# Will this change to a Trainium2 kernel pass its check?

The kernel runs 3 model parts in a row (whispe, codegen350, persimmon) on the 8 cores of one Trainium2 chip. It is written with Tile and Bass and kept as a source tree under src/, which a build step joins into one file. The check builds it, runs it in the instruction-level simulator with the race detector on, and compares the outputs with a reference. The source before the change passes.

## The change

~~~diff
--- a/src/codegen350/ffn.py
+++ b/src/codegen350/ffn.py
@@ -5,13 +5,12 @@
 from src.common.stream import landed
 NUMBER = {(0, 0): 12, (1, 0): 14, (1, 1): 16, (0, 1): 18}
 GELUS = {0: (14, 20), 1: (16, 18)}
-def up(K, b, pair):
-    mem = K.mem
+def up(K, b, pair, tiles=(0, 1)):
     if (b, pair) == (0, 0):
         for j in range(4):
             K.pe.wait_ge(*landed(K, load(f"wu{j}")))
-    for e in range(2):
-        ffn.up(K, NUMBER[b, pair] + e, 2 * pair + e, mem.wu2, CHUNKS, lambda c: quadnorm.gathered(K, b, c))
+    for e in tiles:
+        ffn.up(K, NUMBER[b, pair] + e, 2 * pair + e, K.mem.wu2, CHUNKS, lambda c: quadnorm.gathered(K, b, c))
 def gelu(K, b, pair):
     K.act.wait_ge(K.sem.dn, 12)
     for e in range(2):
@@ -43,6 +42,8 @@
     S, mem, i = K.sem, K.mem, ROUND[b]
     if (n, T) == (0, 0):
         K.pe.wait_ge(S.mg, i + 1)
+    if (i, n, T) == (3, 1, 0):
+        K.pe.wait_ge(S.ex, 24)
     hidden, mixed_rows = terms(K, b)
     ffn.down(K, i, n, T, mixed_rows if n == 0 else hidden + mixed_rows, start=n > 0)
     sent = [((S.sent_p0, 64), (S.sent_p1, 32))[b]] if n == 0 else []
@@ -50,7 +51,4 @@
 def deal(K, b, n):
     S, mem, i, half = K.sem, K.mem, ROUND[b], slice(512 * n, 512 * n + 512)
     ffn.deal(K, i, n, mem.pe[:, b, :, half], mem.part[:, b, :, half], S.r_p[i][n], (S.sent_p0, S.sent_p1)[b])
-def wait_pieces(K):
-    K.pe.wait_ge(K.sem.ea, 8)
-    K.pe.wait_ge(K.sem.ev, 8)
 
--- a/src/common/attention.py
+++ b/src/common/attention.py
@@ -12,13 +12,12 @@
         return min(2 * b + 2, self.keys // 128) if self.causal else self.keys // 128
     def first(self, b, k):
         return max(0, 128 * k - 256 * b) if self.causal else 0
-def score_half(K, A, r, b, T, banks=None):
+def score_half(K, A, r, b, T, banks=None, after=None):
     S, m, banks = K.sem, K.mem, banks or A.score_banks
     q0 = 256 * b + 128 * T
     top = q0 + 128 if A.causal else A.keys
     out = [m.bank(banks[h], 2 if A.keys > 512 else 1) for h in range(2)]
-    if banks == A.score_banks:
-        K.pe.wait_ge(S.mx, 4 * r + 2 * T)
+    K.pe.wait_ge(S.mx, 4 * r + 2 * T if after is None else after)
     spans = [(k, min(top, k + 512)) for k in range(0, top, 512)]
     for k0, k1 in spans:
         for h in range(2):
@@ -30,14 +29,16 @@
         for h in range(2):
             K.pe.matmul(out[h][:, q0:top], lhsT=m.ident[:], rhs=m.mask_qk[:], start=False, stop=True).then_inc(S.sc, 1)
     K.dve.wait_ge(S.sc, 4 * r + 2 * T + 2)
-    n = banks[1] - banks[0]
-    both = m.bank(banks[0], 2 * n).rearrange("q (h k) -> q h k", h=2)[:, :, 0:top]
+    width = 1024 if A.keys > 512 else 512
+    step = (banks[1] - banks[0]) * 512 // width
+    first = banks[0] * 512 // width
+    both = m.psum[:].rearrange("q (x k) -> q x k", k=width)[:, first : first + step + 1 : step, 0:top]
     K.dve.tensor_reduce(out=m.mcol[:, r % 2, T::2], in_=both, axis=AX.X, op=ALU.max, negate=True).then_inc(S.mx, 2)
 def maxima_row(K, A, r, b, bank=None):
     S, m, n = K.sem, K.mem, A.piece0[r]
-    out = m.bank(bank or 4 + n % 2).bitcast(BF)[64:65, 0:512]
+    out = m.bank(4 + n % 2 if bank is None else bank).bitcast(BF)[64:65, 0:512]
     K.pe.wait_ge(S.mx, 4 * r + 4)
-    if n >= 2 and not bank:
+    if n >= 2 and bank is None:
         K.pe.wait_ge(S.ex, n - 1)
     for i in range(4):
         ins = K.pe.transpose(out[:, 128 * i : 128 * i + 128], m.mcol[:, r % 2, i : i + 1], m.ident[:])
--- a/src/persimmon/loads.py
+++ b/src/persimmon/loads.py
@@ -1,7 +1,7 @@
 from src.common.exchange import HERE
 from src.common.kit import row
 FREE = 10
-BEHIND = (("r_mix0", 2), ("r_mix1", 2), ("r_h0", 2), ("r_h1", 2), ("r_h2", 2), ("r_p01", 2), ("r_h3", 2), ("r_h4", 8))
+BEHIND = (("r_mix0", 3), ("r_mix1", 3), ("r_h4", 16))
 def loads(K):
     S, m, w = K.sem, K.mem, lambda n: K.ins["persimmon_" + n]
     wu = w("w_up").rearrange("(f j p u) n -> p (f j) u n", f=2, j=4, u=2)
--- a/src/schedule.py
+++ b/src/schedule.py
@@ -58,7 +58,7 @@
     attention.score_half(K, A, 0, 0, 0)
     K.pe.wait_ge(K.sem.qe, 9)
     consts.warm(K, 8, 4)
-    attention.score_half(K, A, 0, 0, 1, banks=(4, 6))
+    attention.score_half(K, A, 0, 0, 1, banks=(4, 6), after=0)
     attention.maxima_row(K, A, 0, 0)
     attention.score_half(K, A, 1, 1, 0)
     vectors.later_vectors(K)
@@ -85,39 +85,39 @@
                 if b == 0:
                     K.pe.wait_ge(K.sem.colv, 2)
                 attention.maxima_row(K, A, b + 1, b + 1, bank=7)
-            if b == 2 and k == 0:
-                quadnorm.combine(K, 0)
-                oproj.finish(K, 0)
-            if b == 2 and k == 3:
-                quadnorm.turn(K, 0, 0)
-            if b and k == 4:
-                oproj.turn(K, b - 1)
-            if b and k == 5:
-                oproj.project(K, b - 1)
+            if (b, k) == (2, 2):
+                oproj.turn(K, 0)
+            if (b, k) == (2, 3):
+                oproj.project(K, 0)
         attention.values(K, A, b, b, 4)
         attention.values(K, A, b, b, 5)
         if b == 0:
             exchange.wait_hello(K)
         oproj.deal_mix(K, b)
+def whispe_ffn(K):
+    quadnorm.combine(K, 0)
+    oproj.finish(K, 0)
+    oproj.turn(K, 1)
+    quadnorm.turn(K, 0, 0)
+    oproj.project(K, 1)
     quadnorm.combine(K, 1)
-    consts.warm(K, 16, 0)
-def whispe_ffn(K):
+    oproj.finish(K, 1)
+    consts.warm(K, 12, 0)
     for m in range(4):
         ffn1.up(K, 0, m)
         if m == 1:
-            oproj.finish(K, 1)
+            quadnorm.turn(K, 1, 1)
+            oproj.turn(K, 2)
         if m == 2:
-            quadnorm.turn(K, 1, 1)
-    oproj.turn(K, 2)
+            oproj.project(K, 2)
     ffn1.down_first(K, 0)
-    oproj.project(K, 2)
+    quadnorm.combine(K, 2)
+    oproj.finish(K, 2)
     pieces1(K, 0)
     deal1(K, 0)
-    quadnorm.combine(K, 2)
-    oproj.finish(K, 2)
     for m in range(4):
         ffn1.up(K, 1, m)
-        if m == 1:
+        if m == 0:
             quadnorm.turn(K, 2, 2)
     ffn1.down_first(K, 1)
     pieces1(K, 1)
@@ -144,52 +144,66 @@
         ffn1.deal(K, b, n)
 def codegen(K):
     A = second.HEADS
-    heads2(K, 0)
+    qkv2.project(K, 0)
+    qkv2.take(K, 0)
     quadnorm.turn(K, 4, 1)
+    qkv2.rotate(K, 0)
+    qkv2.turn_values(K, 0)
+    ffn2.up(K, 0, 0)
+    ffn2.gelu(K, 0, 0)
+    K.pool.wait_ge(*quadnorm.arrived(K, 4))
     deal1(K, 2)
+    heads2(K, 1)
     out1.send(K, 0)
     out1.send(K, 1)
-    ffn2.up(K, 0, 0)
-    ffn2.gelu(K, 0, 0)
-    heads2(K, 1)
     for pair in range(2):
         ffn2.up(K, 1, pair)
         ffn2.gelu(K, 1, pair)
     K.act.preload_act_table_set("exp_and_others")
     qkv2.wait_heads(K)
     attention.score_half(K, A, 3, 1, 0)
-    ffn2.up(K, 0, 1)
+    ffn2.up(K, 0, 1, tiles=(0,))
     attention.score_half(K, A, 3, 1, 1)
+    ffn2.up(K, 0, 1, tiles=(1,))
+    attention.maxima_row(K, A, 3, 1)
     out1.add(K, 2)
-    attention.maxima_row(K, A, 3, 1)
-    for k in range(4):
-        attention.piece(K, A, 3, 1, k)
-        if k:
-            attention.values(K, A, 3, 1, k - 1)
+    attention.piece(K, A, 3, 1, 0)
+    attention.piece(K, A, 3, 1, 1)
+    K.pe.wait_ge(K.sem.ge, 18)
+    K.pe.wait_ge(K.sem.yq, 3)
+    attention.score_half(K, A, 4, 0, 0, banks=(0, 6))
+    attention.piece(K, A, 3, 1, 2)
+    attention.values(K, A, 3, 1, 0)
+    attention.piece(K, A, 3, 1, 3)
+    attention.values(K, A, 3, 1, 1)
+    attention.score_half(K, A, 4, 0, 1, banks=(0, 6))
+    attention.values(K, A, 3, 1, 2)
     attention.values(K, A, 3, 1, 3)
     ffn2.mixed(K, 1)
+    attention.maxima_row(K, A, 4, 0, bank=0)
     ffn2.down_first(K, 1)
+    attention.piece(K, A, 4, 0, 0)
+    attention.piece(K, A, 4, 0, 1)
     ffn2.turn_mix(K, 1)
     pieces2(K, 1)
     out1.send(K, 2)
-    ffn2.wait_pieces(K)
-    attention.score_half(K, A, 4, 0, 0)
-    attention.score_half(K, A, 4, 0, 1)
-    attention.maxima_row(K, A, 4, 0)
-    out2.add(K, 1)
-    norm3.read(K)
-    attention.piece(K, A, 4, 0, 0)
-    attention.piece(K, A, 4, 0, 1)
-    quadnorm.combine(K, 5)
-    norm3.finish(K)
     attention.values(K, A, 4, 0, 0)
     attention.values(K, A, 4, 0, 1)
     ffn2.mixed(K, 0)
-    quadnorm.turn(K, 5, 2)
-    ffn2.turn_mix(K, 0)
     ffn2.gelu(K, 0, 1)
     ffn2.down_first(K, 0)
-    pieces2(K, 0)
+    ffn2.turn_mix(K, 0)
+    out2.add(K, 1)
+    norm3.read(K)
+    for T in range(2):
+        ffn2.down(K, 0, 0, T)
+    quadnorm.combine(K, 5)
+    norm3.finish(K)
+    ffn2.down(K, 0, 1, 0)
+    quadnorm.turn(K, 5, 2)
+    ffn2.down(K, 0, 1, 1)
+    for n in range(2):
+        ffn2.deal(K, 0, n)
     out2.send(K, 1)
 def heads2(K, b):
     qkv2.project(K, b)
~~~

## Review

The diff reorders src/schedule.py, moves PSUM banks for the score halves, drops wait_pieces and changes load gating in BEHIND. What does the schedule look like before the change, around the reordered functions?

~~~text
$ cat -n src/schedule.py | sed -n '1,80p'
1	from src.codegen350 import config as second
2	from src.codegen350 import ffn as ffn2
3	from src.codegen350 import loads as loads2
4	from src.codegen350 import norm as norm2
5	from src.codegen350 import out as out2
6	from src.codegen350 import qkv as qkv2
7	from src.codegen350 import tables
8	from src.common import attention, consts, exchange, quadnorm, stream, vectors
9	from src.common.exchange import SENT, SHARED
10	from src.persimmon import config as third
11	from src.persimmon import ffn as ffn3
12	from src.persimmon import loads as loads3
13	from src.persimmon import norm as norm3
14	from src.persimmon import out as out3
15	from src.whispe import config as first
16	from src.whispe import ffn as ffn1
17	from src.whispe import loads as loads1
18	from src.whispe import norm_in, oproj, qkv
19	from src.whispe import out as out1
20	def prelude(K):
21	    consts.vectors(K)
22	    consts.units(K)
23	    consts.masks(K)
24	    consts.first_columns(K)
25	def whispe_heads(K):
26	    A = first.HEADS
27	    K.act.preload_act_table_set("exp_and_others")
28	    vectors.quad_tables(K)
29	    consts.warm(K, 36, 6)
30	    K.pe.wait_ge(K.sem.tq4, 2)
31	    stats(K, 0)
32	    for i in (0, 1):
33	        norm_in.normalize(K, i)
34	        norm_in.turn(K, i)
35	    consts.warm(K, 12, 6)
36	    stats(K, 1)
37	    norm_in.gain(K, 0)
38	    for i in (2, 3):
39	        norm_in.normalize(K, i)
40	        norm_in.turn(K, i)
41	    stats(K, 2)
42	    qkv.project(K, 0)
43	    norm_in.gain(K, 1)
44	    keep(K, 0)
45	    for i in (4, 5):
46	        norm_in.normalize(K, i)
47	        norm_in.turn(K, i)
48	    qkv.project(K, 1)
49	    norm_in.gain(K, 2)
50	    keep(K, 1)
51	    qkv.project(K, 2)
52	    keep(K, 2)
53	    exchange.hello(K)
54	    tables.widen(K)
55	    K.pe.wait_ge(K.sem.hev, 20)
56	    K.pe.wait_ge(K.sem.hevv, 4)
57	    K.pe.wait_ge(K.sem.qe, 8)
58	    attention.score_half(K, A, 0, 0, 0)
59	    K.pe.wait_ge(K.sem.qe, 9)
60	    consts.warm(K, 8, 4)
61	    attention.score_half(K, A, 0, 0, 1, banks=(4, 6))
62	    attention.maxima_row(K, A, 0, 0)
63	    attention.score_half(K, A, 1, 1, 0)
64	    vectors.later_vectors(K)
65	    tables.turn(K)
66	    K.pe.wait_ge(K.sem.aug, 12)
67	def stats(K, b):
68	    for i in (2 * b, 2 * b + 1):
69	        norm_in.stats(K, i)
70	def keep(K, b):
71	    for x in range(3):
72	        qkv.keep(K, b, x)
73	def whispe_rounds(K):
74	    A = first.HEADS
75	    ahead = {(0, 1): (1, 1), (0, 4): (2, 0), (1, 1): (2, 1)}
76	    for b in range(3):
77	        for k in range(6):
78	            attention.piece(K, A, b, b, k)
79	            if k >= 2:
80	                attention.values(K, A, b, b, k - 2)
~~~

What does the schedule hold in lines 81 to 160 before the change, with the rest of whispe_rounds and whispe_ffn?

~~~text
$ cat -n src/schedule.py | sed -n '81,160p'
81	            if (b, k) in ahead:
82	                r, T = ahead[b, k]
83	                attention.score_half(K, A, r, r, T)
84	            if (b, k) in ((0, 5), (1, 3)):
85	                if b == 0:
86	                    K.pe.wait_ge(K.sem.colv, 2)
87	                attention.maxima_row(K, A, b + 1, b + 1, bank=7)
88	            if b == 2 and k == 0:
89	                quadnorm.combine(K, 0)
90	                oproj.finish(K, 0)
91	            if b == 2 and k == 3:
92	                quadnorm.turn(K, 0, 0)
93	            if b and k == 4:
94	                oproj.turn(K, b - 1)
95	            if b and k == 5:
96	                oproj.project(K, b - 1)
97	        attention.values(K, A, b, b, 4)
98	        attention.values(K, A, b, b, 5)
99	        if b == 0:
100	            exchange.wait_hello(K)
101	        oproj.deal_mix(K, b)
102	    quadnorm.combine(K, 1)
103	    consts.warm(K, 16, 0)
104	def whispe_ffn(K):
105	    for m in range(4):
106	        ffn1.up(K, 0, m)
107	        if m == 1:
108	            oproj.finish(K, 1)
109	        if m == 2:
110	            quadnorm.turn(K, 1, 1)
111	    oproj.turn(K, 2)
112	    ffn1.down_first(K, 0)
113	    oproj.project(K, 2)
114	    pieces1(K, 0)
115	    deal1(K, 0)
116	    quadnorm.combine(K, 2)
117	    oproj.finish(K, 2)
118	    for m in range(4):
119	        ffn1.up(K, 1, m)
120	        if m == 1:
121	            quadnorm.turn(K, 2, 2)
122	    ffn1.down_first(K, 1)
123	    pieces1(K, 1)
124	    deal1(K, 1)
125	    out1.add(K, 0)
126	    norm2.read(K, 0)
127	    for m in range(4):
128	        ffn1.up(K, 2, m)
129	        if m == 1:
130	            quadnorm.combine(K, 3)
131	            norm2.finish(K, 0)
132	    ffn1.down_first(K, 2)
133	    quadnorm.turn(K, 3, 0)
134	    out1.add(K, 1)
135	    norm2.read(K, 1)
136	    pieces1(K, 2)
137	    quadnorm.combine(K, 4)
138	    norm2.finish(K, 1)
139	def pieces1(K, b):
140	    for n, T in ffn1.PIECES:
141	        ffn1.down(K, b, n, T)
142	def deal1(K, b):
143	    for n in range(2):
144	        ffn1.deal(K, b, n)
145	def codegen(K):
146	    A = second.HEADS
147	    heads2(K, 0)
148	    quadnorm.turn(K, 4, 1)
149	    deal1(K, 2)
150	    out1.send(K, 0)
151	    out1.send(K, 1)
152	    ffn2.up(K, 0, 0)
153	    ffn2.gelu(K, 0, 0)
154	    heads2(K, 1)
155	    for pair in range(2):
156	        ffn2.up(K, 1, pair)
157	        ffn2.gelu(K, 1, pair)
158	    K.act.preload_act_table_set("exp_and_others")
159	    qkv2.wait_heads(K)
160	    attention.score_half(K, A, 3, 1, 0)
~~~

The diff calls attention.score_half with new banks 0 and 6 for round 4. What does src/common/attention.py do, with its semaphores and banks?

~~~text
$ cat -n src/common/attention.py | sed -n '1,80p'
1	from dataclasses import dataclass
2	from src.common.kit import ACT, ALU, AX, BF, block, heads
3	SCALE = 0.125
4	@dataclass(frozen=True)
5	class Attention:
6	    keys: int
7	    causal: bool
8	    piece0: dict
9	    score_banks: tuple
10	    mix_bank: int
11	    def chunks(self, b):
12	        return min(2 * b + 2, self.keys // 128) if self.causal else self.keys // 128
13	    def first(self, b, k):
14	        return max(0, 128 * k - 256 * b) if self.causal else 0
15	def score_half(K, A, r, b, T, banks=None):
16	    S, m, banks = K.sem, K.mem, banks or A.score_banks
17	    q0 = 256 * b + 128 * T
18	    top = q0 + 128 if A.causal else A.keys
19	    out = [m.bank(banks[h], 2 if A.keys > 512 else 1) for h in range(2)]
20	    if banks == A.score_banks:
21	        K.pe.wait_ge(S.mx, 4 * r + 2 * T)
22	    spans = [(k, min(top, k + 512)) for k in range(0, top, 512)]
23	    for k0, k1 in spans:
24	        for h in range(2):
25	            last = not A.causal and k1 == top
26	            ins = K.pe.matmul(out[h][:, k0:k1], lhsT=m.qn[heads(h), q0 : q0 + 128], rhs=m.kn[heads(h), k0:k1], start=True, stop=not A.causal or k1 < top)
27	            if last:
28	                ins.then_inc(S.sc, 1)
29	    if A.causal:
30	        for h in range(2):
31	            K.pe.matmul(out[h][:, q0:top], lhsT=m.ident[:], rhs=m.mask_qk[:], start=False, stop=True).then_inc(S.sc, 1)
32	    K.dve.wait_ge(S.sc, 4 * r + 2 * T + 2)
33	    n = banks[1] - banks[0]
34	    both = m.bank(banks[0], 2 * n).rearrange("q (h k) -> q h k", h=2)[:, :, 0:top]
35	    K.dve.tensor_reduce(out=m.mcol[:, r % 2, T::2], in_=both, axis=AX.X, op=ALU.max, negate=True).then_inc(S.mx, 2)
36	def maxima_row(K, A, r, b, bank=None):
37	    S, m, n = K.sem, K.mem, A.piece0[r]
38	    out = m.bank(bank or 4 + n % 2).bitcast(BF)[64:65, 0:512]
39	    K.pe.wait_ge(S.mx, 4 * r + 4)
40	    if n >= 2 and not bank:
41	        K.pe.wait_ge(S.ex, n - 1)
42	    for i in range(4):
43	        ins = K.pe.transpose(out[:, 128 * i : 128 * i + 128], m.mcol[:, r % 2, i : i + 1], m.ident[:])
44	    ins.then_inc(S.mr, 1)
45	    K.act.wait_ge(S.mr, r + 1)
46	    K.act.copy(out=m.qa[64:65, :, block(b)], in_=out.rearrange("o (h q) -> o h q", h=2)).then_inc(S.mq, 1)
47	def piece(K, A, r, b, k):
48	    S, m, n, f = K.sem, K.mem, A.piece0[r] + k, A.first(b, k)
49	    bank = m.bank(4 + n % 2)
50	    if k == 0:
51	        K.pe.wait_ge(S.mq, r + 1)
52	    if n >= 2:
53	        K.pe.wait_ge(S.ex, n - 1)
54	    diagonal = A.causal and 128 * k >= 256 * b
55	    K.pe.matmul(bank[:, 0:256], lhsT=m.ident[:], rhs=m.qn[:, 0:256], start=True, stop=True)
56	    for h in range(2):
57	        at = 256 * h + f
58	        ins = K.pe.matmul(bank[:, at : 256 * h + 256], lhsT=m.ka[:, h, 128 * k : 128 * k + 128], rhs=m.qa[:, h, 256 * b + f : 256 * b + 256], start=True, stop=not diagonal)
59	        if diagonal:
60	            ins = K.pe.matmul(bank[:, at : at + 128], lhsT=m.ident[:], rhs=m.mask_kq[:], start=False, stop=True)
61	    ins.then_inc(S.s2, 1)
62	    K.act.wait_ge(S.s2, n + 1)
63	    if n >= 4:
64	        K.act.wait_ge(S.av, n - 3)
65	    both = bank.rearrange("k (h q) -> k h q", h=2)
66	    K.act.activation(out=m.pT[:, n % 4, :, f:256], in_=both[:, :, f:256], func=ACT.Exp, scale=SCALE).then_inc(S.ex, 1)
67	def values(K, A, r, b, k):
68	    S, m, n = K.sem, K.mem, A.piece0[r] + k
69	    bank = m.bank(A.mix_bank)
70	    K.pe.wait_ge(S.ex, n + 1)
71	    if k == 0 and r:
72	        K.pe.wait_ge(S.mix, r)
73	        if r == 4:
74	            K.pe.wait_ge(S.mg, 4)
75	    for T in range(2):
76	        if A.causal and 128 * k >= 256 * b + 128 * (T + 1):
77	            continue
78	        for h in range(2):
79	            ins = K.pe.matmul(
80	                bank[:, 65 * (2 * T + h) : 65 * (2 * T + h) + 65], lhsT=m.pT[:, n % 4, h, 128 * T : 128 * T + 128], rhs=m.v[:, k, h, :],
~~~

The diff removes wait_pieces and adds an ex wait in the down step of src/codegen350/ffn.py. What does the whole file hold before the change?

~~~text
$ cat -n src/codegen350/ffn.py | sed -n '1,60p'
1	from src.codegen350.config import CHUNKS, HEADS, ROUND, load
2	from src.common import ffn, quadnorm
3	from src.common.attention import mix
4	from src.common.kit import BF, halves_first
5	from src.common.stream import landed
6	NUMBER = {(0, 0): 12, (1, 0): 14, (1, 1): 16, (0, 1): 18}
7	GELUS = {0: (14, 20), 1: (16, 18)}
8	def up(K, b, pair):
9	    mem = K.mem
10	    if (b, pair) == (0, 0):
11	        for j in range(4):
12	            K.pe.wait_ge(*landed(K, load(f"wu{j}")))
13	    for e in range(2):
14	        ffn.up(K, NUMBER[b, pair] + e, 2 * pair + e, mem.wu2, CHUNKS, lambda c: quadnorm.gathered(K, b, c))
15	def gelu(K, b, pair):
16	    K.act.wait_ge(K.sem.dn, 12)
17	    for e in range(2):
18	        m = 2 * pair + e
19	        ffn.gelu(K, NUMBER[b, pair] + e, K.mem.colb[:, 2 + e, 2 + pair : 3 + pair], K.mem.hid[:, b, m, :])
20	def turn_mix(K, b):
21	    S, m, r = K.sem, K.mem, ROUND[b]
22	    out = m.bank(HEADS.mix_bank).bitcast(BF)[:, 640:896]
23	    K.pe.wait_ge(S.mix, r + 1)
24	    for T in range(2):
25	        ins = K.pe.transpose(out[:, 128 * T : 128 * T + 128], m.mix[:, r, T, :], m.ident[:])
26	    ins.then_inc(S.mt, 1)
27	    K.act.wait_ge(S.mt, r + 1)
28	    K.act.copy(out=halves_first(m.mixT[:, b, :]), in_=out.rearrange("q (s T p) -> q s T p", s=8, T=2)).then_inc(S.mg, 1)
29	def mixed(K, b):
30	    mix(K, HEADS, ROUND[b], b)
31	def terms(K, b):
32	    return [(K.mem.hid[:, b, k, :], K.mem.wd2[:, k, :]) for k in range(4)], [(K.mem.mixT[:, b, :], K.mem.wo2)]
33	def down_first(K, b):
34	    i, hidden = ROUND[b], terms(K, b)[0]
35	    if i == 3:
36	        for name in ("wo", "wd0", "wd1", "wd2", "wd3"):
37	            K.pe.wait_ge(*landed(K, load(name)))
38	    for pair in range(2):
39	        K.pe.wait_ge(K.sem.ge, GELUS[b][pair])
40	        for T in range(2):
41	            ffn.down(K, i, 0, T, hidden[2 * pair : 2 * pair + 2], start=pair == 0, stop=False)
42	def down(K, b, n, T):
43	    S, mem, i = K.sem, K.mem, ROUND[b]
44	    if (n, T) == (0, 0):
45	        K.pe.wait_ge(S.mg, i + 1)
46	    hidden, mixed_rows = terms(K, b)
47	    ffn.down(K, i, n, T, mixed_rows if n == 0 else hidden + mixed_rows, start=n > 0)
48	    sent = [((S.sent_p0, 64), (S.sent_p1, 32))[b]] if n == 0 else []
49	    ffn.keep(K, i, n, T, mem.part[:, b, T, 512 * n : 512 * n + 512], sent)
50	def deal(K, b, n):
51	    S, mem, i, half = K.sem, K.mem, ROUND[b], slice(512 * n, 512 * n + 512)
52	    ffn.deal(K, i, n, mem.pe[:, b, :, half], mem.part[:, b, :, half], S.r_p[i][n], (S.sent_p0, S.sent_p1)[b])
53	def wait_pieces(K):
54	    K.pe.wait_ge(K.sem.ea, 8)
55	    K.pe.wait_ge(K.sem.ev, 8)
~~~

src/codegen350/ffn.py passes its tiles and pieces on to up, gelu, down and deal of src/common/ffn.py. Which banks, eviction engines and semaphore counts do they use?

~~~text
$ cat -n src/common/ffn.py | sed -n '1,45p'
1	from src.common.exchange import deal_rows
2	from src.common.kit import ACT, halves_first
3	def slot_of(K, t):
4	    return K.mem.bank(t % 4 // 2)[:, 256 * (t % 2) : 256 * (t % 2) + 256]
5	def up(K, t, m, weight, chunks, rhs):
6	    S = K.sem
7	    if t >= 4 and t % 2 == 0:
8	        K.pe.wait_ge(S.ge, t - 2)
9	    for c in range(chunks):
10	        ins = K.pe.matmul(slot_of(K, t), lhsT=weight[:, c, 128 * m : 128 * m + 128], rhs=rhs(c), start=c == 0, stop=c == chunks - 1)
11	    ins.then_inc(S.up, 1)
12	def gelu(K, t, bias, hid):
13	    K.act.wait_ge(K.sem.up, t + 2 - t % 2)
14	    K.act.activation(out=halves_first(hid), in_=slot_of(K, t), func=ACT.Gelu_apprx_tanh, bias=bias).then_inc(K.sem.ge, 1)
15	def down(K, i, n, T, terms, start=True, stop=True):
16	    S, d = K.sem, 4 * i + 2 * n + T
17	    e = d // 2
18	    if e >= 2 and start:
19	        K.pe.wait_ge((S.ea, S.ev)[T], e - 1)
20	    for k, (l, r) in enumerate(terms):
21	        ins = K.pe.matmul(
22	            K.mem.bank(2 + d % 4), lhsT=l[:, 128 * T : 128 * T + 128], rhs=r[:, 512 * n : 512 * n + 512],
23	            start=start and k == 0, stop=stop and k == len(terms) - 1,
24	        )
25	    if stop:
26	        ins.then_inc(S.dn, 1)
27	def keep(K, i, n, T, dst, sent=()):
28	    S, d = K.sem, 4 * i + 2 * n + T
29	    eng = (K.act, K.dve)[T]
30	    for gate in sent:
31	        eng.wait_ge(*gate)
32	    eng.wait_ge(S.dn, d + 1)
33	    (K.act.copy if T == 0 else K.dve.tensor_copy)(out=dst, in_=K.mem.bank(2 + d % 4)).then_inc((S.ea, S.ev)[T], 1)
34	def deal(K, i, n, dst, src, arrival, sent):
35	    S, e = K.sem, 2 * i + n
36	    K.pool.wait_ge(S.ea, e + 1)
37	    K.pool.wait_ge(S.ev, e + 1)
38	    deal_rows(K, dst, src, arrival, sent)
~~~

The schedule imports quadnorm from src.common, and the diff moves its combine and turn. Which engines, banks, semaphores and slots do read, combine, finish, turn, gathered and arrived use?

~~~text
$ cat -n src/common/quadnorm.py | sed -n '1,60p'
1	from src.common.exchange import HERE, gather
2	from src.common.kit import ALU, BF, EPS
3	DV0 = 12
4	def chain_bank(K, q):
5	    return K.mem.bank(7 if q < 3 else 6)
6	def read(K, q, src):
7	    S, st, mv = K.sem, K.mem.stat[:, q, :], K.mem.mv[:, q, :]
8	    K.dve.bn_stats(out=st, in_=src).then_inc(S.dv, 1)
9	    K.dve.wait_ge(S.dv, DV0 + 4 * q + 1)
10	    K.dve.bn_aggr(out=mv, in_=st).then_inc(S.dv, 1)
11	    K.dve.wait_ge(S.dv, DV0 + 4 * q + 2)
12	    K.dve.scalar_tensor_tensor(out=mv[:, 1:2], in0=mv[:, 0:1], scalar=mv[:, 0:1], in1=mv[:, 1:2], op0=ALU.mult, op1=ALU.add).then_inc(S.cmb, 1)
13	def combine(K, q):
14	    S, m = K.sem, K.mem
15	    K.pe.wait_ge(S.cmb, q + 1)
16	    K.pe.matmul(chain_bank(K, q)[:, 256:258], lhsT=m.quad[:].rearrange("k j t -> k (j t)"), rhs=m.mv[:, q, :], start=True, stop=True).then_inc(S.cmo, 1)
17	def finish(K, q, src, gain=None, bias=None):
18	    S, m = K.sem, K.mem
19	    mom = chain_bank(K, q)[:, 256:258]
20	    cent, out, var, rstd = m.cent[:, q % 2, :], m.hq[:, q % 2, :], m.var[:, q : q + 1], m.rstd[:, q : q + 1]
21	    K.dve.wait_ge(S.cmo, q + 1)
22	    K.dve.tensor_scalar(out=var, in0=mom[:, 0:1], scalar1=mom[:, 0:1], scalar2=mom[:, 1:2], op0=ALU.mult, op1=ALU.subtract).then_inc(S.dv, 1)
23	    K.dve.wait_ge(S.dv, DV0 + 4 * q + 3)
24	    K.dve.tensor_scalar(out=var, in0=var, scalar1=-1.0, scalar2=EPS, op0=ALU.mult, op1=ALU.add).then_inc(S.vr, 1)
25	    K.pool.wait_ge(S.vr, q + 1)
26	    K.pool.tensor_tensor(out=rstd, in0=var, in1=m.half[:], op=ALU.pow).then_inc(S.pw, 1)
27	    if gain is not None:
28	        K.dve.scalar_tensor_tensor(out=cent, in0=src, scalar=mom[:, 0:1], in1=gain, op0=ALU.subtract, op1=ALU.mult).then_inc(S.dv, 1)
29	        K.dve.wait_ge(S.dv, DV0 + 4 * q + 4)
30	    K.dve.wait_ge(S.pw, q + 1)
31	    if q >= 2:
32	        K.dve.wait_ge(S.tq, q - 1)
33	    if gain is not None:
34	        K.dve.scalar_tensor_tensor(out=out, in0=cent, scalar=rstd, in1=bias, op0=ALU.mult, op1=ALU.add).then_inc(S.hq, 1)
35	    else:
36	        K.dve.tensor_scalar(out=out, in0=src, scalar1=mom[:, 0:1], scalar2=rstd, op0=ALU.subtract, op1=ALU.mult).then_inc(S.hq, 1)
37	def turn(K, q, slot):
38	    S, m = K.sem, K.mem
39	    out = chain_bank(K, q).bitcast(BF)[:, 640:896]
40	    K.pe.wait_ge(S.hq, q + 1)
41	    for u in range(2):
42	        t = K.pe.transpose(out[:, 128 * u : 128 * u + 128], m.hq[:, q % 2, u:256:2], m.ident[:])
43	    t.then_inc(S.tq, 1)
44	    K.act.wait_ge(S.tq, q + 1)
45	    K.act.copy(out=m.hT[:, q, :], in_=out).then_inc(S.hs, 1)
46	    K.pool.wait_ge(S.hs, q + 1)
47	    gather(K, m.every[:, slot], m.hT[:, q, :], S.r_h[q])
48	def gathered(K, slot, c):
49	    j, u = divmod(c, 2)
50	    at = 32 * (4 * u + j)
51	    return K.mem.every[:, slot, :, at : at + 32]
52	def arrived(K, q):
53	    return K.sem.r_h[q], HERE
~~~

The schedule imports oproj from src.whispe, and the diff moves its turn, project and finish. Which banks, semaphores and engines do they use?

~~~text
$ cat -n src/whispe/oproj.py | sed -n '1,60p'
1	from src.common import quadnorm
2	from src.common.attention import mix
3	from src.common.exchange import HERE, deal_tokens
4	from src.common.kit import ALU, BF, quarter, rows_of
5	from src.common.stream import landed
6	from src.whispe.config import HEADS, load
7	def deal_mix(K, b):
8	    S, m = K.sem, K.mem
9	    mix(K, HEADS, b, b)
10	    K.pool.wait_ge(S.mix, b + 1)
11	    deal_tokens(K, m.mixg[:, b], m.mix[:, b], S.r_mix[b])
12	def turn(K, b):
13	    S, m = K.sem, K.mem
14	    out = m.bank(7).bitcast(BF)[:, 640:896]
15	    if b:
16	        K.pe.wait_ge(S.hs, b)
17	    else:
18	        K.pe.wait_ge(S.mq, 3)
19	    K.pe.wait_ge(S.r_mix[b], HERE)
20	    for s in range(8):
21	        ins = K.pe.transpose(out[:, 32 * s : 32 * s + 32], m.mixg[:, b, s, :], m.ident[0:32, 0:32])
22	    ins.then_inc(S.mt, 1)
23	    K.dve.wait_ge(S.mt, b + 1)
24	    K.dve.tensor_copy(out=m.mixgT[:, b % 2], in_=out.rearrange("p (s t) -> p s t", s=8)).then_inc(S.mg, 1)
25	def project(K, b):
26	    S, m, out = K.sem, K.mem, K.mem.bank(7)[:, 0:256]
27	    if b == 0:
28	        for j in range(4):
29	            K.dve.wait_ge(*landed(K, load(f"xq{j}")))
30	    K.pe.wait_ge(S.mg, b + 1)
31	    for j in range(4):
32	        K.pe.matmul(out[rows_of(j)], lhsT=m.ones[0:1, 0:32], rhs=m.bo1[0:1, quarter(j)], start=True, stop=False)
33	    for s in range(8):
34	        if b == 0 and s % 2 == 0:
35	            K.pe.wait_ge(*landed(K, load(f"wo{s // 2}")))
36	        for j in range(4):
37	            ins = K.pe.matmul(out[rows_of(j)], lhsT=m.mixgT[:, b % 2, s, :], rhs=m.wo1[:, s, quarter(j)], start=False, stop=s == 7)
38	    ins.then_inc(S.zp, 1)
39	    K.dve.wait_ge(S.zp, b + 1)
40	    K.dve.tensor_tensor(out=m.z[:, b, :], in0=out, in1=m.xq[:, b, :], op=ALU.add).then_inc(S.zc, 1)
41	    K.dve.wait_ge(S.zc, b + 1)
42	    quadnorm.read(K, b, m.z[:, b, :])
43	def finish(K, b):
44	    m = K.mem
45	    if b == 0:
46	        K.dve.wait_ge(K.sem.tq4, 2)
47	    quadnorm.finish(K, b, m.z[:, b, :], m.tableq[:, 0, :], m.tableq[:, 1, :])
~~~

Two hazards stand out: bank 0 used by scores against slots of src/common/ffn.py, and engine order cycles. The attention lines named piece0 and score_banks without their values, and src/codegen350/ffn.py takes HEADS and ROUND from its config. What does src/codegen350/config.py set?

~~~text
$ cat -n src/codegen350/config.py | sed -n '1,30p'
1	from src.common.attention import Attention
2	from src.whispe.config import LOADS as BEFORE
3	NAME = "codegen350_"
4	CHUNKS = 8
5	ROUND = {1: 3, 0: 4}
6	HEADS = Attention(keys=512, causal=True, piece0={3: 18, 4: 22}, score_banks=(2, 3), mix_bank=7)
7	LOADS = "wq wk wv wo wu0 wu1 wu2 wu3 wd0 wd1 wd2 wd3".split()
8	Q0 = 9
9	AUG0 = 12
10	def load(name):
11	    return len(BEFORE) + LOADS.index(name)
~~~

In the changed schedule oproj.turn(K, 1) stands before quadnorm.turn(K, 0, 0), yet src/whispe/oproj.py line 16 waits on hs of 1. Which lines of src touch the hs semaphore?

~~~text
$ grep -rnE '\bhs\b|S\.tq\b|sem\.tq\b|"hs"' src
src/common/fold.py:7:        K.pe.wait_ge(S.hs, f + 3 if f < 3 else f + 2)
src/common/quadnorm.py:32:        K.dve.wait_ge(S.tq, q - 1)
src/common/quadnorm.py:43:    t.then_inc(S.tq, 1)
src/common/quadnorm.py:44:    K.act.wait_ge(S.tq, q + 1)
src/common/quadnorm.py:45:    K.act.copy(out=m.hT[:, q, :], in_=out).then_inc(S.hs, 1)
src/common/quadnorm.py:46:    K.pool.wait_ge(S.hs, q + 1)
src/common/sems.py:7:    dv cmb cmo vr pw hq tq hs
src/whispe/oproj.py:16:        K.pe.wait_ge(S.hs, b)
src/persimmon/out.py:11:        K.pe.wait_ge(S.hs, 6)
~~~

The grep over src showed src/common/quadnorm.py line 45 as the one incrementer of hs, on ACT after the PE transposes of lines 41 to 43. The order of the layer functions decides whether anything increments hs before whispe_ffn. What do lines 240 to 262 of src/schedule.py run, and with which scopes?

~~~text
$ cat -n src/schedule.py | sed -n '238,265p'
238	    out3.landed_on(K, K.act, 3)
239	    K.pool.nop().then_inc(S.fin, 1)
240	    K.act.nop().then_inc(S.fin, 1)
241	def weights(K):
242	    stream.stream(K, 0, loads1.first_loads(K))
243	    stream.stream(K, first.load("wo0"), loads1.loads(K))
244	    stream.stream(K, second.load("wq"), loads2.loads(K))
245	    stream.stream(K, third.load("wu0"), loads3.loads(K))
246	def layers(K):
247	    S, m = K.sem, K.mem
248	    prelude(K)
249	    done = {(S.got0, 1): [K.y0[:, :]], (S.got1, 1): [K.y1[:, :]], **{(S.got2[n], 1): [K.y2[n][:, :]] for n in range(4)}, (S.fin, 2): [*(t[:] for t in m.placed), m.psum[:]]}
250	    with K.tc.tile_critical(name="layers", done=done):
251	        weights(K)
252	        whispe_heads(K)
253	        whispe_rounds(K)
254	        whispe_ffn(K)
255	        codegen(K)
256	        persimmon(K)
257	        finish(K)
258	    K.sp.dma_start(out=K.outs[0][:, :], in_=K.y0[:, :])
259	    K.sp.dma_start(out=K.outs[1][:, :], in_=K.y1[:, :])
260	    for n in range(4):
261	        K.sp.dma_start(out=K.outs[2][:, 512 * n : 512 * n + 512], in_=K.y2[n][:, :])
~~~

The banks of persimmon decide whether bank 0 is free after the new maxima row of round 4. Which slots and waits does src/persimmon/ffn.py up use?

~~~text
$ cat -n src/persimmon/ffn.py | sed -n '1,45p'
1	from src.common import ffn
2	from src.common.exchange import deal_rows
3	from src.common.kit import ACT, ALU, halves_first
4	from src.common.stream import landed
5	from src.persimmon.config import BLOCK, CHUNKS, TILE0, load
6	from src.persimmon.norm import wait_chunk
7	def hid(K):
8	    return K.mem.hid[:].rearrange("p b m t -> p (b m) t")
9	def up(K, m):
10	    def rhs(c):
11	        if m == 0:
12	            K.pe.wait_ge(*landed(K, load(f"wu{c}")))
13	            wait_chunk(K, c)
14	        return K.mem.h3[:, c, :]
15	    ffn.up(K, TILE0 + m, m, K.mem.wu3, CHUNKS, rhs)
16	def relu(K, m):
17	    S, mem, t = K.sem, K.mem, TILE0 + m
18	    K.act.wait_ge(S.up, t + 2 - t % 2)
19	    if m >= 4:
20	        K.act.wait_ge(S.sq, m - 3)
21	    r = mem.relu3[:, m % 4, :]
22	    K.act.activation(out=r, in_=ffn.slot_of(K, t), func=ACT.Relu, bias=mem.colb[:, 2 + m % 2, 4 + m // 2 : 5 + m // 2]).then_inc(S.ge, 1)
23	    K.dve.wait_ge(S.ge, t + 1)
24	    if m == 0:
25	        K.dve.wait_ge(S.dn, 20)
26	    split = r.rearrange("q (s T p) -> q s T p", T=2, s=8)
27	    K.dve.tensor_tensor(out=halves_first(hid(K)[:, m, :]), in0=split, in1=split, op=ALU.mult).then_inc(S.sq, 1)
28	def down_first(K, n, T):
29	    if (n, T) == (0, 0):
30	        K.pe.wait_ge(K.sem.sq, 4)
31	        for k in range(4):
32	            for half in range(2):
33	                K.pe.wait_ge(*landed(K, load(f"wd{k}{half}")))
34	    ffn.down(K, BLOCK, n, T, terms(K)[:4], stop=False)
35	def terms(K):
36	    return [(hid(K)[:, k, :], K.mem.wd3[:, k, :]) for k in range(8)]
37	def down(K, n, T):
38	    S, mem = K.sem, K.mem
39	    if (n, T) == (0, 0):
40	        K.pe.wait_ge(S.sq, 8)
41	        for k in range(4, 8):
42	            for half in range(2):
43	                K.pe.wait_ge(*landed(K, load(f"wd{k}{half}")))
44	    ffn.down(K, BLOCK, n, T, terms(K)[4:], start=False)
45	    part = mem.part[:].rearrange("p T a c -> p T (a c)")
~~~

src/persimmon/ffn.py reaches slot_of from TILE0 on. src/schedule.py line 250 puts all layers inside tc.tile_critical. In the changed whispe_ffn, PE meets oproj.turn(K, 1) before quadnorm.turn(K, 0, 0).

## Verdict

1. The change moves the second output projection of whispe and the norm steps of block 0 from whispe_rounds into whispe_ffn (project(0) stays in whispe_rounds, project(2) was in whispe_ffn before): combine(0), finish(0), oproj.turn(1), quadnorm.turn(0, 0), project(1). src/whispe/oproj.py is not edited.
2. oproj.turn(1) makes PE wait for hs >= 1 (oproj.py lines 15 and 16). The grep over src shows one incrementer of hs: the ACT copy in src/common/quadnorm.py line 45, behind tq >= q + 1 (line 44), which the PE transposes of lines 41 to 43 raise.
3. Before, quadnorm.turn(0, 0) stood at (b, k) = (2, 3) and oproj.turn(1) at (2, 4) (src/schedule.py lines 91 to 94), so hs could reach 1. Now PE stands at hs >= 1 with the transposes that lead to it behind, on the same engine. ACT waits for tq, PE for hs: a cycle, with hs at 0. This weighs most and fires.
4. Bank 0 for round 4: PE waits ge >= 18, the mx waits cover the maxima row, and piece waits mq before later tiles: closed.
5. Banks 4 and 5: ex >= 24 before down (3, 1, 0) covers both pieces: closed.
6. That tile_critical keeps the written order: likely.

Forecast: deadlock.

## The check

~~~text
tile_stack_whispe_codegen350_persimmon.py: 32 modules, 1320 lines
E   concourse.bass_interp.DeadlockException: Deadlock detected!
Core 5 deadlocked waiting for Sem183 (r_h4), sem=0 is_ge 16 in I-325
Core 5 deadlocked waiting for Sem137 (tq), sem=0 is_ge 1 in I-1194
Core 5 deadlocked waiting for Sem138 (hs), sem=0 is_ge 1 in I-1179
Core 5 deadlocked waiting for Sem138 (hs), sem=0 is_ge 1 in I-1196
Core 5 deadlocked waiting for Sem127 (mt), sem=1 is_ge 2 in I-1189
(cores stuck: [0, 1, 2, 3, 4, 5, 6, 7]; every core's waits and its program are in check.log)
1 failed
~~~

## Finding the cause

The run stopped as a deadlock: hs and tq at 0 and mt at 1 on core 5, with all eight cores stuck, so oproj.turn(K, 1) blocking before quadnorm.turn(K, 0, 0) fits. Which waits do I-1179, I-1194, I-1196, I-1189 and I-325 have in check.log?

~~~text
$ grep -rnE 'I-(1179|1194|1196|1189|325)\b' check.log
17: Core 5 deadlocked waiting for Sem183 (r_h4), sem=0 is_ge 16 in instruction I-325
18: Core 5 deadlocked waiting for Sem137 (tq), sem=0 is_ge 1 in instruction I-1194
19: Core 5 deadlocked waiting for Sem138 (hs), sem=0 is_ge 1 in instruction I-1179
20: Core 5 deadlocked waiting for Sem138 (hs), sem=0 is_ge 1 in instruction I-1196
21: Core 5 deadlocked waiting for Sem127 (mt), sem=1 is_ge 2 in instruction I-1189
1321: Core 7 deadlocked waiting for Sem183 (r_h4), sem=0 is_ge 16 in instruction I-325
1322: Core 7 deadlocked waiting for Sem137 (tq), sem=0 is_ge 1 in instruction I-1194
1323: Core 7 deadlocked waiting for Sem138 (hs), sem=0 is_ge 1 in instruction I-1179
1324: Core 7 deadlocked waiting for Sem138 (hs), sem=0 is_ge 1 in instruction I-1196
1325: Core 7 deadlocked waiting for Sem127 (mt), sem=1 is_ge 2 in instruction I-1189
1845: Core 6 deadlocked waiting for Sem137 (tq), sem=0 is_ge 1 in instruction I-1194
1846: Core 6 deadlocked waiting for Sem138 (hs), sem=0 is_ge 1 in instruction I-1179
1847: Core 6 deadlocked waiting for Sem138 (hs), sem=0 is_ge 1 in instruction I-1196
1848: Core 6 deadlocked waiting for Sem127 (mt), sem=1 is_ge 2 in instruction I-1189
1849: Core 6 deadlocked waiting for Sem183 (r_h4), sem=0 is_ge 16 in instruction I-325
1921: Core 3 deadlocked waiting for Sem137 (tq), sem=0 is_ge 1 in instruction I-1194
1922: Core 3 deadlocked waiting for Sem138 (hs), sem=0 is_ge 1 in instruction I-1179
1923: Core 3 deadlocked waiting for Sem138 (hs), sem=0 is_ge 1 in instruction I-1196
1924: Core 3 deadlocked waiting for Sem127 (mt), sem=1 is_ge 2 in instruction I-1189
1925: Core 3 deadlocked waiting for Sem183 (r_h4), sem=0 is_ge 16 in instruction I-325
(80 lines in all)
~~~

By the waits listed and the code, I-1179 is the PE wait on hs, I-1194 the ACT copy on tq, I-1196 the Pool send on hs, I-1189 the DVE copy on mt, I-325 the SP wait on r_h4. Both copies read bf16 columns 640 to 896 of bank 7, so the hs wait guards shared PSUM bytes and is kept here. Does restoring the order of the two turns let the run finish?

PE stands at I-1179, the wait hs >= 1 that oproj.turn(K, 1) issues at src/whispe/oproj.py line 16. The ACT copy I-1194 (src/common/quadnorm.py lines 44 and 45) is what raises hs; it waits for tq >= 1 from the PE transposes of quadnorm.turn(K, 0, 0), lines 41 to 43. The change to src/schedule.py put oproj.turn(K, 1) ahead of that turn in whispe_ffn, so PE waits for work queued behind itself. DVE (I-1189, mt at 1 of 2), Pool (I-1196, hs) and SP (I-325, r_h4) wait as a result. Both turns use the same bytes of bank 7 (bf16 columns 640 to 896), so this try keeps the wait and takes back the order: quadnorm.turn(K, 0, 0) first.

~~~diff
--- a/src/schedule.py
+++ b/src/schedule.py
@@ -97,8 +97,8 @@
 def whispe_ffn(K):
     quadnorm.combine(K, 0)
     oproj.finish(K, 0)
+    quadnorm.turn(K, 0, 0)
     oproj.turn(K, 1)
-    quadnorm.turn(K, 0, 0)
     oproj.project(K, 1)
     quadnorm.combine(K, 1)
     oproj.finish(K, 1)
~~~

The check likely passes: PE raises tq, ACT raises hs to 1, and oproj.turn(K, 1) then goes on to mt of 2. The later oproj.turn(K, 2) already stands behind quadnorm.turn(K, 1, 1), and the new bank waits of round 4 likely hold.

~~~text
tile_stack_whispe_codegen350_persimmon.py: 32 modules, 1320 lines
Relative error of output 0 in the simulator: 3.332e-03
Relative error of output 1 in the simulator: 4.743e-03
Relative error of output 2 in the simulator: 5.639e-03
1 passed
~~~

The fix was run again with one part left out at a time (lines of the changed kernel):
- src/schedule.py:100: needed; without it: E   concourse.bass_interp.DeadlockException: Deadlock detected!
- src/schedule.py:101: needed; without it: E   concourse.bass_interp.WorkerRaceCondition: Worker process crashed during simulation: 1 (exit code 1), 2 (exit code 1), 3 (exit code 1), 4 (exit code 1), 5 (exit code 1), 6 (exit code 1), 7 (exit c

## Why

In the changed src/schedule.py, whispe_ffn called oproj.turn(K, 1) before quadnorm.turn(K, 0, 0). The first makes PE wait for hs >= 1 (src/whispe/oproj.py, line 16). hs is raised by the ACT copy in src/common/quadnorm.py, line 45, which waits for tq from PE transposes of quadnorm.turn, here queued behind the blocked wait. The run ended with all eight cores stuck; core 5 showed hs and tq at 0 and mt at 1 of 2. Swapping the two calls, with nothing else changed, made the check pass.

In the source before the change and in the version that passed, each oproj.turn(K, b) with b of 1 or 2 came after quadnorm.turn(K, b - 1, b - 1), whose copy raises hs to b; the order that put oproj.turn(K, 1) first deadlocked.

Read before the verdict: src/schedule.py:1-80, src/schedule.py:81-160, src/common/attention.py:1-80, src/codegen350/ffn.py:1-60, src/common/ffn.py:1-45, src/common/quadnorm.py:1-60, src/whispe/oproj.py:1-60, src/codegen350/config.py:1-30, src/schedule.py:238-265, src/persimmon/ffn.py:1-45.
